# Will this change to a Trainium2 kernel pass its check?

The kernel runs 3 model parts in a row (retnet, hunyuan, clip) on the 8 cores of one Trainium2 chip. It is written with Tile and Bass and kept as a source tree under src/, which a build step joins into one file. The check builds it, runs it in the instruction-level simulator with the race detector on, and compares the outputs with a reference. The source before the change passes.

## The change

~~~diff
--- a/src/clip/attention.py
+++ b/src/clip/attention.py
@@ -41,7 +41,7 @@
     width = sum(2 * r.n for _, r in runs)
     groups = [[h] for h in pair] if s.n == P else [list(pair)]
     per_group = 1 + (width > 512)
-    arrivals = [("k", l, c.name) for c in CHUNKS[:ch.index + 1]]
+    arrivals = [("k", l, c.name) for c in CHUNKS[:ch.index + 1]] + ["finished" if ch.index else ("landed", 3)]
     yield Cost(
         ("pe", mm(width, len(pair))), join=pair == PAIRS[0], bank="s", banks=len(groups) * per_group, hold=1,
         room=("smask", len(groups), 2), needs=arrivals, rank=2)
@@ -90,7 +90,7 @@
     L.plan.later(Cost(("dve", 0.1 + (tiles - cut) * cols * 0.0006), rank=2, sets=("pt", l, ch.name, pair)),
                  lambda: nc.vector.tensor_copy(pt[:, cut:], ps[:, cut:]))
     yield Cost(("pe", mm(cols, tiles) * 1.15), bank="mm", rank=2,
-               needs=[("pt", l, ch.name, pair)] + [("v", l, c.name) for c in CHUNKS[:ch.index + 1]])
+               needs=[("pt", l, ch.name, pair), "free"] + [("v", l, c.name) for c in CHUNKS[:ch.index + 1]])
     rows = HD * len(pair)
     values = []
     for c, r in runs:
--- a/src/clip/layer.py
+++ b/src/clip/layer.py
@@ -2,6 +2,7 @@
 from src.common.handover import stores
 from src.common.planner import Cost
 from src.clip.attention import attend
+from src.hunyuan.config import NT
 from src.clip.config import CHUNKS, GROUP, LAYERS
 from src.clip.exchanges import RINGS, RINGS_KV, all_gather, open_exchanges, scatter_partials, send_cost, swap
 from src.clip.ffn import ffn_down, ffn_up
@@ -66,8 +67,10 @@
 def open_up(L):
     yield Cost(("pool", 0.1), needs=[("recv", 1)])
     open_exchanges(L)
-    yield Cost(("pool", 1.0), needs=[("recv", 5)], sets="free")
-    clear_heads(L)
+    yield Cost(("pool", 0.3))
+    clear_heads(L, ["kown_a"])
+    yield Cost(("pool", 0.8), needs=[("made", NT - 1)], sets="free")
+    clear_heads(L, [f"{name}_{ch.name}" for ch in CHUNKS for name in ("kown", "mix") if name + ch.name != "kowna"])
 def strands(L, before, handover):
     first = [("stores", stores(handover)), ("rows", normalise_rows(L)), ("open", open_up(L))]
     ahead = [("w", weight_strand(L), -9), *((*s, -8) for s in first), *((*s, -7) for s in before(L))]
--- a/src/clip/loads.py
+++ b/src/clip/loads.py
@@ -67,7 +67,7 @@
             depth = DEPTH[name][l]
             for m in range(MT):
                 last = {"sets": (f"w_{name}", l), "lag": 2.0} if m == MT - 1 else {}
-                needs = [] if m else used(name, l - 1) or ["free"]
+                needs = [] if m else used(name, l - 1) or [("sent", NT - 1)]
                 if name == "down" and not l and not m:
                     needs = [(e, ch.name) for e in ("residual", "normed") for ch in CHUNKS] + [("stored", NT - 1)]
                 yield Cost(("dma", 0.33 / RATE[depth]), needs=needs, **last)
--- a/src/clip/norm.py
+++ b/src/clip/norm.py
@@ -38,7 +38,7 @@
     L.nc.gpsimd.tensor_tensor(x[:], x[:], along(L.col(name, l), 2, ch.own), op=ALU.add)
 def reduce_partials(L, ch, which, sums, last=False):
     ident, cols = L.ident[:], MT * ch.own
-    yield Cost(("pe", mm(cols)), bank="t", keep=True, rank=1)
+    yield Cost(("pe", mm(cols)), bank="t", keep=True, rank=1, needs=["settled"])
     x, part, recv = L.t[f"x_{ch.name}"], L.t[f"part_{ch.name}"], L.t[f"recv{which}_{ch.name}"]
     ps = L.bank("t", [P, MT, ch.own])
     own = part[:, bass.ds(L.rank_pe, 1), :, :].rearrange("p o m t -> p (o m) t")
--- a/src/clip/plan.py
+++ b/src/clip/plan.py
@@ -63,14 +63,14 @@
     L.nc.gpsimd.memset(L.tile("w_o", "w_o", [P, 3, DIM], BF)[HD:P, 2, :], 0.0)
 def head_tiles(L):
     for ch in CHUNKS:
+        first = ch is CHUNKS[0]
         for name in ("q", "kown", "mix"):
-            L.tile("heads", f"{name}_{ch.name}", [P, 3, ch.n], BF)
+            L.tile("heads_a" if first and name != "mix" else "heads", f"{name}_{ch.name}", [P, 3, ch.n], BF)
         if ch.n == P:
-            L.tile("heads", f"vown_{ch.name}0", [P, QKV], BF)
-def clear_heads(L):
-    for ch in CHUNKS:
-        for name in ("kown", "mix"):
-            L.nc.gpsimd.memset(L.t[f"{name}_{ch.name}"][HD:P, 2, :], 0.0)
+            L.tile("vown_a" if first else "heads", f"vown_{ch.name}0", [P, QKV], BF)
+def clear_heads(L, names):
+    for name in names:
+        L.nc.gpsimd.memset(L.t[name][HD:P, 2, :], 0.0)
 def v_tiles(L, ch, s, l):
     i = ch.subs.index(s)
     if s.n == P:
--- a/src/clip/project.py
+++ b/src/clip/project.py
@@ -8,9 +8,10 @@
 def attention_input(L, ch, l):
     return L.t[f"ha_{ch.name}" if l else f"h0_{ch.name}"]
 def line_up(L, ch, l):
-    yield Cost(("pool", 0.1 + MT * ch.n / 1200), join=True, rank=2)
+    first = ch is CHUNKS[0] and not l
+    yield Cost(("pool", 0.1 + MT * ch.n / 1200), join=True, rank=2, needs=[] if first else ["free"])
     h = attention_input(L, ch, l)
-    hv = L.chunk_tile("hid", "hv", ch, [P, MT, ch.n], BF)
+    hv = L.chunk_tile("hv_a" if first else "hid", "hv", ch, [P, MT, ch.n], BF)
     for s in ch.subs:
         src = h[:, :, :, s.at:s.at + s.own].rearrange("p r m t -> p m r t")
         dst = hv[:, :, s.q0:s.q0 + s.n].rearrange("p m (r t) -> p m r t", r=GROUP)
@@ -32,7 +33,7 @@
         L.exchanges.release(("k", l - 1, ch.name))
         L.plan.mark = nc.scalar.activation(kown[:, i, :], ps[:], ACTF.Identity, bias=L.col("b_k01", l)[:, i:i + 1])
     for i in range(2):
-        yield from project(L, ch, l, "w_k", i * P, partial(empty, i), needs=[("cols", 1), "free"])
+        yield from project(L, ch, l, "w_k", i * P, partial(empty, i), needs=[("cols", 1)] + ["free"] * (ch is not CHUNKS[0]))
     if l:
         if ch is CHUNKS[0]:
             yield Cost(("dve", 0.3), needs=[("w_k", l), ("w_q", l)], rank=3, sets=("w_k4", l))
--- a/src/clip/start.py
+++ b/src/clip/start.py
@@ -44,7 +44,7 @@
     L.rank_dve = rank
 def first_residual(L, ch):
     no = ch.own
-    yield Cost(("pe", 0.4 * len(ch.tiles)), bank="t", rank=6, needs=[("landed", ch.tiles[-1])])
+    yield Cost(("pe", 0.4 * len(ch.tiles)), bank="t", rank=6, needs=[("landed", ch.tiles[-1]), "free"])
     ps = L.bank("t", [P, MT, no])
     for m in range(MT):
         cols = slice(m * P, (m + 1) * P)
--- a/src/common/memory.py
+++ b/src/common/memory.py
@@ -75,14 +75,17 @@
 48384   25600  clip.w_up             clip.start        clip.layers
 73984   12800  clip.h                hunyuan.down      clip.layers
 86784   1920   clip.recv_c           hunyuan.down      clip.layers
-88704   6400   clip.norm             clip.start        clip.layers
+92544  2560   clip.hv_a             hunyuan.down      clip.start
+88704  6400   clip.norm             clip.layers       clip.layers
 95328   2560   clip.voth             hunyuan.down      clip.layers
 98272   7680   clip.w_o              hunyuan.up        clip.layers
 105952  7680   clip.recv             hunyuan.down      clip.layers
 113632  25600  clip.w_down           clip.layers       clip.layers
 139232  19456  clip.softmax          clip.start        clip.layers
 160096  15360  clip.yall             hunyuan.up        clip.layers
-176992  7040   clip.heads            clip.start        clip.layers
+175456 1536   clip.heads_a          hunyuan.down      clip.layers
+211680 1152   clip.vown_a           hunyuan.down      clip.layers
+176992 7040   clip.heads            clip.start        clip.layers
 184032  3200   clip.x                clip.start        clip.layers
 187232  6400   clip.hid              clip.start        clip.layers
 193888  5120   clip.koth             hunyuan.down      clip.layers
--- a/src/hunyuan/ffn.py
+++ b/src/hunyuan/ffn.py
@@ -32,7 +32,7 @@
     ps = L.bank("gate", [P, 4, 128])
     for i in range(GATE_TILES):
         product(L, ps[:, i, :], [(L.m5[:, i, j:j + 1].to_broadcast([P, 128]), L.ident[:]) for j in range(2)])
-    L.gsl, (_, at) = L.keep("gsl", [P, SL]), own_features(L, L.nc.scalar)
+    _, at = own_features(L, L.nc.scalar)
     L.nc.scalar.copy(L.gsl[:], rows(ps[:])[:, bass.ds(at, SL)])
 @scoped
 def residual_rows(L):
--- a/src/hunyuan/layer.py
+++ b/src/hunyuan/layer.py
@@ -151,21 +151,31 @@
         up_second(L, ht)
     L.handover = Handover(L, "handover.second", NT, SL)
     L.down_block = L.handover.open([f"{n}{tt}" for n in ("recv", "rows") for tt in range(NT)], also=L.recv)
+SPARE = NT - 1
 def down(L, host):
     for tt in range(NT):
+        if tt == SPARE:
+            yield Cost(("pe", 0.0))
+            host.plan.phase(0)
         part = L.part.next()
         for i, cols in enumerate(DOWN_COLS):
-            last = {"sets": ("recv", tt), "lag": 4.5 + tt} if i == len(DOWN_COLS) - 1 else {}
-            yield Cost(("pe", 0.0029 * (cols.stop - cols.start)), bank="mm", rank=1)
+            ends = i == len(DOWN_COLS) - 1
+            yield Cost(("pe", 0.0029 * (cols.stop - cols.start)), bank="mm", rank=6 if tt == SPARE else 1,
+                       sets=("made", tt) if ends else None)
             d = down_matmul(L, host, tt, cols)
-            host.plan.later(Cost(("act", 0.6), rank=1, **last), partial(down_empty, L, tt, d, part, cols))
+            host.plan.later(Cost(("act", 0.6), rank=1, sets=("recv", tt) if ends else None, lag=4.5 + min(tt, 3)),
+                            partial(down_empty, L, tt, d, part, cols))
+            if ends:
+                host.plan.later(Cost(("pool", 0.0), rank=1, sets=("sent", tt)), lambda: None)
 def finish(L, host):
     for tt in range(NT):
         yield Cost(("pe", 0.75), bank="t", needs=[("recv", tt)], rank=0)
         total = down_sum(L, host, tt)
         host.plan.later(Cost(("dve", 0.8), sets=("landed", tt), lag=5.0, rank=0), partial(down_finish, L, tt, total))
+        if tt == SPARE:
+            host.plan.later(Cost(("dve", 0.0), sets="finished", rank=0), lambda: None)
     yield Cost(("pool", 0.0), join=True)
     L.stream.hold(L.recv)
-    yield Cost(("pool", 0.1), needs=[("v", 0, "a")])
+    yield Cost(("pool", 0.1), needs=[("v", 0, "b")], sets="settled")
     L.handover.all_sent()
 
--- a/src/hunyuan/plan.py
+++ b/src/hunyuan/plan.py
@@ -19,7 +19,7 @@
 def constants(L):
     L.ones = filled(L.nc.vector, L.keep("ones", [P, 512], BF), 1.0)
     L.eps = filled(L.nc.vector, L.keep("eps", [P, 1]), EPS)
-    L.modT = L.keep("modT", [P, 66])
+    L.modT, L.gsl = L.keep("modT", [P, 66]), L.keep("gsl", [P, SL])
 def head_tiles(L):
     nc = L.nc
     L.qT, L.kT = (L.take("qkv", n, [P, 2, T], BF) for n in ("qT", "kT"))
~~~

## Review

The change adds pool placements in src/common/memory.py and changes planner events. The question for this look: how does memory.py define placements, lifetimes and the neighbours of clip.hv_a, clip.heads_a and clip.vown_a?

~~~text
$ cat -n src/common/memory.py | sed -n '1,80p'
1	STAGES = (
2	    "retnet.start retnet.attention retnet.ffn retnet.down retnet.more retnet.last "
3	    "hunyuan.qkv hunyuan.attention hunyuan.query hunyuan.cross hunyuan.up hunyuan.down clip.start clip.layers"
4	).split()
5	END = 212832
6	PLAN = """
7	0       256    ident                 retnet.start      clip.layers
8	
9	256     9632   retnet.keep           retnet.start      retnet.last
10	9888    24672  retnet.xts            retnet.start      retnet.last
11	34560   56320  retnet.proj           retnet.start      retnet.attention
12	34560   36864  retnet.ffn            retnet.ffn        retnet.last
13	90880   20480  retnet.right          retnet.start      retnet.attention
14	72544   64     retnet.y_stats        retnet.ffn        retnet.last
15	86624   2048   retnet.hid            retnet.ffn        retnet.last
16	88704   8256   retnet.x1             retnet.ffn        retnet.down
17	96960   8256   retnet.x1_late        retnet.ffn        retnet.more
18	105216  2048   retnet.hidT           retnet.ffn        retnet.last
19	111360  576    retnet.small          retnet.start      retnet.last
20	111936  7264   retnet.turned         retnet.start      retnet.down
21	119200  11328  retnet.early          retnet.start      retnet.ffn
22	130528  16384  retnet.w_o            retnet.start      retnet.ffn
23	146912  16384  retnet.w_up           retnet.start      retnet.more
24	163296  24576  retnet.landing        retnet.start      retnet.attention
25	187872  24576  retnet.landing_late   retnet.start      retnet.ffn
26	
27	107264  3264   own_rows              retnet.down       hunyuan.qkv
28	186176  26112  handover.first        retnet.down       hunyuan.qkv
29	113632  16896  handover.second       hunyuan.down      clip.start
30	
31	256     33728  hunyuan.heads         hunyuan.qkv       hunyuan.cross
32	33984   384    hunyuan.rstd          hunyuan.cross     hunyuan.up
33	34560   13824  hunyuan.text          hunyuan.qkv       hunyuan.attention
34	34560   11072  hunyuan.own           hunyuan.query     hunyuan.up
35	45632   2112   hunyuan.x2tok         hunyuan.query     hunyuan.down
36	72608  5632   hunyuan.w_o_mid       hunyuan.attention hunyuan.query
37	174912 11264  hunyuan.w_o_first     retnet.ffn        hunyuan.query
38	194624 14080  hunyuan.w_o_late      hunyuan.attention hunyuan.query
39	48384   16896  hunyuan.w_up          hunyuan.cross     hunyuan.up
40	65280   8448   hunyuan.part          hunyuan.up        hunyuan.down
41	79360   8448   hunyuan.residual      hunyuan.query     hunyuan.up
42	71424   1120   hunyuan.bias_rows     retnet.down       retnet.last
43	79360   7040   hunyuan.z             retnet.last       hunyuan.qkv
44	88672   8288   hunyuan.qkv           retnet.more       hunyuan.attention
45	97280   15936  hunyuan.scores        hunyuan.attention hunyuan.attention
46	88992   17856  hunyuan.cross         hunyuan.query     hunyuan.cross
47	88992   1408   hunyuan.down          hunyuan.up        hunyuan.down
48	208736  2112   hunyuan.o             hunyuan.down      hunyuan.down
49	96160   2112   hunyuan.xb            hunyuan.up        hunyuan.up
50	106848  4608   hunyuan.up            hunyuan.up        hunyuan.up
51	113632  5632   hunyuan.w_mod2        retnet.more       hunyuan.qkv
52	119264  11264  hunyuan.norm          retnet.down       hunyuan.qkv
53	113632  16896  hunyuan.w_mod345      hunyuan.attention hunyuan.query
54	113632  16896  hunyuan.gathered      hunyuan.cross     hunyuan.up
55	130528  12672  hunyuan.keep          retnet.down       hunyuan.down
56	143200  16896  hunyuan.hT            retnet.last       hunyuan.qkv
57	163296  11616  hunyuan.w_qkv         retnet.ffn        hunyuan.qkv
58	143200  30976  hunyuan.w_co          hunyuan.attention hunyuan.cross
59	107264 2112   hunyuan.mixT          hunyuan.query     hunyuan.query
60	143200  16896  hunyuan.recv          hunyuan.down      hunyuan.down
61	72608  11264  hunyuan.w_mod01       retnet.ffn        retnet.down
62	48384  22528  hunyuan.w_cq          hunyuan.attention hunyuan.query
63	186176 8448   hunyuan.w_cq_late     hunyuan.attention hunyuan.query
64	208736  2112   hunyuan.x1b           hunyuan.query     hunyuan.query
65	176992  16896  hunyuan.w_down        hunyuan.up        hunyuan.down
66	199520  9216   hunyuan.hid           hunyuan.up        hunyuan.down
67	
68	256     20480  clip.w_qkv            hunyuan.up        clip.layers
69	20736   2560   clip.masks            hunyuan.up        clip.layers
70	23296   2048   clip.small            hunyuan.up        clip.layers
71	25344   6400   clip.part             hunyuan.down      clip.layers
72	31744   2240   clip.first            hunyuan.up        clip.start
73	33984   10240  clip.normed           hunyuan.down      clip.start
74	33984   14208  clip.mlp              clip.layers       clip.layers
75	48384   25600  clip.w_up             clip.start        clip.layers
76	73984   12800  clip.h                hunyuan.down      clip.layers
77	86784   1920   clip.recv_c           hunyuan.down      clip.layers
78	88704   6400   clip.norm             clip.start        clip.layers
79	95328   2560   clip.voth             hunyuan.down      clip.layers
80	98272   7680   clip.w_o              hunyuan.up        clip.layers
~~~

Lines 1 to 80 of memory.py give byte offset, size, first stage and last stage of pools; clip.hv_a (92544, 2560) lies in the last part of the old clip.norm. The question for this look: what else sits near 175456 and 211680, and how are stages and overlaps enforced?

~~~text
$ cat -n src/common/memory.py | sed -n '81,160p'
81	105952  7680   clip.recv             hunyuan.down      clip.layers
82	113632  25600  clip.w_down           clip.layers       clip.layers
83	139232  19456  clip.softmax          clip.start        clip.layers
84	160096  15360  clip.yall             hunyuan.up        clip.layers
85	176992  7040   clip.heads            clip.start        clip.layers
86	184032  3200   clip.x                clip.start        clip.layers
87	187232  6400   clip.hid              clip.start        clip.layers
88	193888  5120   clip.koth             hunyuan.down      clip.layers
89	199520  7680   clip.y                clip.start        clip.layers
90	207200  4480   clip.norm2            clip.start        clip.layers
91	"""
92	BANKS = """
93	retnet.v       0 7 6 0 0 0
94	retnet.g       5 4 3 2 2 6
95	retnet.qk      2 1 2 6 1 3
96	retnet.pre     0 5
97	retnet.st      2 7 1 7 5 7 2 4
98	retnet.mix     0 4 5 3 4 1
99	retnet.mixT    5 3 4 6 6 0
100	retnet.o       1 7 5 7 6 7
101	retnet.x1      5 3 2 3 2 7
102	retnet.u       4 5
103	retnet.hidT    1 6 6 6 6 6
104	retnet.d       0 1 2 3
105	retnet.sum     7
106	
107	hunyuan.cond   7
108	hunyuan.mod    7 7 3
109	hunyuan.bqkv   6
110	hunyuan.heads  7
111	hunyuan.vec    6
112	hunyuan.turn   0 1 2
113	hunyuan.qk     3 4
114	hunyuan.v      5 6
115	hunyuan.turnqk 7
116	hunyuan.max    0 1 2 3 4 5 0 1 2 0 1 5
117	hunyuan.half   0 1
118	hunyuan.exp    2 4
119	hunyuan.row    7
120	hunyuan.pv     6
121	hunyuan.text   0 1
122	hunyuan.kv     4 5
123	hunyuan.textk  6
124	hunyuan.xown   1 2
125	hunyuan.mix    3
126	hunyuan.o      0 1 2
127	hunyuan.cq     0 1
128	hunyuan.cqn    2
129	hunyuan.cs     3 4 7 3 0 1 4 7
130	hunyuan.cturn  5
131	hunyuan.cpv    6
132	hunyuan.mix2   2
133	hunyuan.co     0 1 7
134	hunyuan.mean   3
135	hunyuan.var    4
136	hunyuan.gate   5
137	hunyuan.bup    7
138	hunyuan.up     0 1 2 3 4 5
139	hunyuan.x2     6 7
140	hunyuan.warm   6 7 6 6 6 6
141	
142	clip.mm        0 1 2
143	clip.s         3 4
144	clip.t         6 7 5
145	"""
146	AREAS = {name: (int(lo), int(size), STAGES.index(a), STAGES.index(b))
147	         for lo, size, name, a, b in (line.split() for line in PLAN.splitlines() if line)}
148	TURNS = {kind: [int(b) for b in banks] for kind, *banks in (line.split() for line in BANKS.splitlines() if line)}
149	def check():
150	    for name, (lo, size, a, b) in AREAS.items():
151	        assert 0 <= lo and lo + size <= END and lo % 32 == 0 and a <= b, name
152	        for other, (lo2, size2, a2, b2) in AREAS.items():
153	            apart = lo + size <= lo2 or lo2 + size2 <= lo or b < a2 or b2 < a
154	            assert other == name or apart, (name, other)
155	    assert all(0 <= b < 8 for banks in TURNS.values() for b in banks)
~~~

The check in lines 149 to 155 of memory.py asks that any two PLAN rows be apart in bytes or in stages; the new rows share no bytes with another row in their stages. The question for this look: where in src/clip/plan.py are the heads, vown and other tiles made?

~~~text
$ cat -n src/clip/plan.py | sed -n '1,80p'
1	from src.common.arena import Tenant
2	from src.common.machine import Layer
3	from src.common.memory import TURNS
4	from src.common.names import BF, F32, P
5	from src.common.planner import Planner
6	from src.clip.config import CHUNKS, DIES, DIM, GROUP, HD, LAYERS, MT, QKV, RUNS, VECTORS
7	SCRATCH = {
8	    "fn_stats": ("first", [P, 24], F32, 2), "fn_mv": ("first", [P, 2], F32, 2),
9	    "fn_rstd": ("first", [P, 1], F32, 2),
10	    "smask": ("softmax", [P, 640], F32, 4), "rowmax": ("softmax", [P, 8], F32, 8),
11	    "tanh": ("mlp", [P, 512], F32, 2), "up_z": ("mlp", [P, 512], F32, 2),
12	}
13	def chunk_scratch(ch):
14	    own, row = [P, MT, ch.own], [P, ch.own]
15	    keys, live, turned = ((256, 4, 512), (512, 4, 1024), (640, 2, 640))[ch.index]
16	    return {
17	        "normed": ("normed", [P, DIM], BF, 2), "probs": ("softmax", [P, keys], BF, live),
18	        "pt": ("mlp", [P, turned], BF, 1), "x_out": ("mlp", own, BF, 1),
19	        "ln_c": ("norm", own, F32, 1), "ln_cg": ("norm", own, F32, 1),
20	        "ln_x": ("norm2", own, BF, 1), "ln_sq": ("norm2", own, BF, 1),
21	        **{n: ("norm2", row, F32, 1) for n in ("ln_var", "rs_y", "rs_r", "rs_p")},
22	    }
23	QKV_PLACES = {"w_k": 0, "w_v": 6400, "w_q": 12800}
24	class Clip(Layer):
25	    def __init__(self, m, ins, out):
26	        super().__init__(m, Tenant(m.arena, "clip"), ins, out)
27	        self.t = {}
28	        self.w, self.vec, self.copied = {}, {}, {}
29	        rotations = {kind: len(TURNS["clip." + kind]) for kind in ("mm", "s", "t")}
30	        rotations |= {name: SCRATCH[name][-1] for name in ("smask", "tanh")}
31	        self.plan = Planner(rotations, m.nc.named_scope)
32	        ring = lambda name, area, *how: self.mem.ring(area, name, *how)
33	        self.rings = {name: ring(name, *how) for name, how in SCRATCH.items()}
34	        for ch in CHUNKS:
35	            own = {name: how for name, how in chunk_scratch(ch).items() if name != "normed" or ch.name != "c"}
36	            self.rings |= {(name, ch.name): ring(name, *how) for name, how in own.items()}
37	        self.rings["normed", "c"] = self.rings["normed", "a"]
38	    def tile(self, area, name, shape, dtype, offset=None):
39	        how = (area, name, shape, dtype)
40	        self.t[name] = self.take(*how) if offset is None else self.at(*how, offset)
41	        return self.t[name]
42	    def chunk_tile(self, area, name, ch, shape, dtype):
43	        return self.tile(area, f"{name}_{ch.name}", shape, dtype, (0, 2560, 5120)[ch.index])
44	    def col(self, name, l):
45	        table, _, count = VECTORS[name]
46	        return self.vec[table][name][:, l * count:(l + 1) * count]
47	    def scratch(self, name, ch=None, shape=None):
48	        return self.rings[(name, ch.name) if ch else name].next(shape)
49	def stream_tiles(L):
50	    for ch in CHUNKS:
51	        for which in "am":
52	            L.tile("h", f"h{which}_{ch.name}", [P, GROUP, MT, ch.own], BF)
53	            L.tile("recv_c" if ch.name == "c" else "recv", f"recv{which}_{ch.name}", [P, GROUP - 1, MT, ch.own], BF)
54	        for l in range(LAYERS):
55	            L.tile("koth", f"koth{l}_{ch.name}", [P, 3, ch.n], BF)
56	            if ch.n == P:
57	                L.tile("voth", f"voth{l}_{ch.name}0", [P, QKV], BF)
58	    for l in range(LAYERS):
59	        L.tile("koth", f"v_tail{l}", [P, QKV], BF)
60	    yall = L.tile("yall", "yall", [P, len(RUNS), DIES, DIM], BF)
61	    for run in range(len(RUNS)):
62	        L.nc.gpsimd.memset(yall[:, run].rearrange("p d f -> p (d f)").bitcast(F32), 0.0)
63	    L.nc.gpsimd.memset(L.tile("w_o", "w_o", [P, 3, DIM], BF)[HD:P, 2, :], 0.0)
64	def head_tiles(L):
65	    for ch in CHUNKS:
66	        for name in ("q", "kown", "mix"):
67	            L.tile("heads", f"{name}_{ch.name}", [P, 3, ch.n], BF)
68	        if ch.n == P:
69	            L.tile("heads", f"vown_{ch.name}0", [P, QKV], BF)
70	def clear_heads(L):
71	    for ch in CHUNKS:
72	        for name in ("kown", "mix"):
73	            L.nc.gpsimd.memset(L.t[f"{name}_{ch.name}"][HD:P, 2, :], 0.0)
74	def v_tiles(L, ch, s, l):
75	    i = ch.subs.index(s)
76	    if s.n == P:
77	        return L.t[f"vown_{ch.name}{i}"][:], L.t[f"voth{l}_{ch.name}{i}"][:], False
78	    return L.t[f"v_tail{l}"][0:HD, :], L.t[f"v_tail{l}"][HD:P, :], True
79	def weight_tile(L, name, l):
80	    shape = {"w_q": [P, MT, QKV + HD], "w_k": [P, MT, QKV], "w_v": [P, MT, QKV]}.get(name, [P, MT, DIM])
~~~

The question for this look: what do the down and sum helpers of src/hunyuan/ffn.py read and write, and which engine does each use?

~~~text
$ cat -n src/hunyuan/ffn.py | sed -n '20,99p'
20	    nc.vector.tensor_reduce(L.bup[:], bps[:], AXX, ALU.add)
21	    nc.vector.tensor_tensor(L.bup[:], L.bup[:], L.vec["b_up"], ALU.add)
22	GATE_TILES = 3
23	def own_features(L, engine):
24	    core = L.m.index(engine)
25	    return core * KT // 8 - core // 7, (core * KT % 8) * (SL // KT) + core // 7 * 128
26	def split_gate(L):
27	    L.m5 = L.keep("m5", [P, GATE_TILES, 2], BF)
28	    first, _ = own_features(L, L.nc.vector)
29	    two_parts(L, L.m5, L.modT[:, bass.ds(first + 3 * KT, GATE_TILES)])
30	@scoped
31	def own_gate(L):
32	    ps = L.bank("gate", [P, 4, 128])
33	    for i in range(GATE_TILES):
34	        product(L, ps[:, i, :], [(L.m5[:, i, j:j + 1].to_broadcast([P, 128]), L.ident[:]) for j in range(2)])
35	    L.gsl, (_, at) = L.keep("gsl", [P, SL]), own_features(L, L.nc.scalar)
36	    L.nc.scalar.copy(L.gsl[:], rows(ps[:])[:, bass.ds(at, SL)])
37	@scoped
38	def residual_rows(L):
39	    gb = L.keep("gb5", [P, KT])
40	    L.nc.vector.tensor_tensor(gb[:], L.modT[:, 3 * KT:4 * KT], L.vec["b_down"], ALU.mult)
41	    xb = L.take("xb", "xb", [P, KT, OWN], BF)
42	    L.nc.vector.tensor_tensor(xb[:], L.x2T[:], spread(gb[:], OWN), ALU.add)
43	    for m0, m1 in ((0, 6), (6, KT)):
44	        tp = L.bank("x2", [P, 8, 128], BF)
45	        turn(L, [(tp[0:OWN, m - m0, :], xb[:, m, :]) for m in range(m0, m1)])
46	        L.nc.scalar.copy(L.x2rows[:, 128 * m0:128 * m1], rows(tp[0:OWN, 0:m1 - m0, :]))
47	    L.cross_block.send(L.x2tok[:], L.x2rows[:], "x2tok", rearrange="R (t j) (S n) -> S (R j) t n", sizes={"j": 16, "n": SL})
48	def _up_term(L, hf, ht, kt):
49	    return L.wup.row(kt)[:, 128 * ht:128 * ht + 128], L.cAll[hf][:, :, kt, :]
50	def _up_finish(L, up, hf, ht):
51	    u = L.u3.next()
52	    L.nc.vector.tensor_tensor(u[:], up[:], L.rall[:, :, HALF * hf:HALF * hf + HALF], ALU.mult)
53	    dst = L.hid[:, ht, 3 * hf:3 * hf + 3, :].rearrange("p i (r j) -> p r i j", r=8)
54	    L.nc.scalar.activation(dst, u[:].rearrange("p r (i j) -> p r i j", j=16), ACTF.Gelu_apprx_tanh, bias=L.bup[:, ht:ht + 1])
55	@scoped
56	def up_first(L, meanwhile):
57	    ups = [L.bank("up", [P, 8, HALF]) for _ in range(HT)]
58	    for kt in range(KT):
59	        for ht in range(HT):
60	            product(L, ups[ht][:], [_up_term(L, 0, ht, kt)], opens=kt == 0, closes=kt == KT - 1)
61	    meanwhile()
62	    for ht in range(HT):
63	        _up_finish(L, ups[ht], 0, ht)
64	@scoped
65	def up_second(L, ht):
66	    _up_finish(L, summed(L, "up", [P, 8, HALF], [_up_term(L, 1, ht, kt) for kt in range(KT)]), 1, ht)
67	DOWN_COLS = slice(0, 512), slice(512, 1024), slice(1024, D)
68	@scoped
69	def down_matmul(L, host, tt, cols):
70	    n, d = cols.stop - cols.start, host.bank("mm", [P, 512])
71	    product(L, d[:, 0:n], [(L.hid[:, ht, tt, :], L.wdn.row(ht)[:, cols]) for ht in range(HT)])
72	    return d
73	@scoped
74	def down_empty(L, tt, d, part, cols):
75	    L.nc.scalar.copy(part[:, cols], d[:, 0:cols.stop - cols.start])
76	    if cols is DOWN_COLS[-1]:
77	        L.down_block.send(L.recv[tt][:], part[:], f"recv{tt}", rearrange="R p (S n) -> S p R n", sizes={"n": SL})
78	@scoped
79	def down_sum(L, host, tt):
80	    return summed(host, "t", [P, SL], [(L.ident[:], L.recv[tt][:, c, :]) for c in range(8)])
81	@scoped
82	def down_finish(L, tt, total):
83	    o, gated = L.o.next(), L.gated.next()
84	    L.nc.vector.tensor_tensor(gated[:], total[:], L.gsl[:], ALU.mult)
85	    L.nc.vector.tensor_tensor(o[:], gated[:], L.x2tok[:, tt, :], ALU.add)
86	    L.handover.send(tt, o[:], f"rows{tt}")
~~~

Line 35 of hunyuan/ffn.py took gsl late in keep. The question for this look: what do Handover and open in src/common/handover.py wait on and send?

~~~text
$ cat -n src/common/handover.py | sed -n '1,80p'
1	from src.common.exchange import open_block
2	from src.common.names import BF, CORES, F32, P, U16
3	from src.common.planner import Cost
4	from src.common.tiles import rows
5	GROUP = 128
6	MOMENTS = 8
7	def group_of(ap, g, groups):
8	    at = g % groups * GROUP
9	    return ap[:, g // groups, at:at + GROUP].bitcast(BF)
10	class Handover:
11	    def __init__(self, L, area, tiles, cols, groups=0):
12	        self.L, self.sources, self.tiles, self.cols, self.per = L, [], tiles, cols, groups
13	        self.slot, self.dtype = ([groups * (GROUP + MOMENTS)], U16) if groups else ([cols], BF)
14	        self.landed = [L.take(area, f"rows{b}", [P, CORES, *self.slot], self.dtype) for b in range(tiles)]
15	    def open(self, names, also=()):
16	        self.block = open_block(self.L, [*also, *self.landed], [*names, "sent"])
17	        return self.block
18	    def send(self, b, src, name):
19	        self.block.share(self.landed[b][:], src, name, sent="sent")
20	        self.sources.append(src)
21	    def add_moments(self, src, stats):
22	        for g in range(self.per):
23	            self.L.nc.vector.bn_stats(out=stats[:, 6 * g:6 * g + 6], in_=src[:, GROUP * g:GROUP * g + GROUP].bitcast(BF))
24	        self.L.nc.vector.tensor_copy(
25	            out=src[:, self.cols:].bitcast(F32).rearrange("p (n w) -> p n w", w=2),
26	            in_=stats.rearrange("p (n w) -> p n w", w=3)[:, :, 1:3])
27	    def merge_moments(self, b, mv, triples, groups):
28	        half = 2 * self.per
29	        cores = triples.shape[1] // (3 * half)
30	        self.L.nc.vector.tensor_copy(
31	            out=triples.rearrange("p (r n w) -> p r n w", n=half, w=3)[:, :, :, 1:3],
32	            in_=self.landed[b][:, 0:cores, self.cols:].bitcast(F32).rearrange("p r (n w) -> p r n w", w=2))
33	        self.L.nc.vector.bn_aggr(out=mv, in_=triples[:, 0:6 * groups])
34	    def columns(self, b):
35	        return self.landed[b][:, :, 0:self.cols].bitcast(BF)
36	    def all_sent(self):
37	        self.block.all_sent("sent", len(self.sources), self.sources)
38	    def rows(self, b, n):
39	        return rows(self.landed[b][:])[:, 0:n]
40	    def store(self, b):
41	        sp, out = self.L.nc.sync, self.L.out[b * P:(b + 1) * P, :].rearrange("t (c d) -> t c d", c=CORES)
42	        sp.dma_start(out=out, in_=self.columns(b), cond=self.L.m.index(sp) == 0)
43	def stores(handover):
44	    for b in range(handover.tiles):
45	        yield Cost(("dma", 0.1), needs=[("landed", b)], sets=("stored", b))
46	        handover.store(b)
47	        handover.L.stream.hold([handover.landed[b]])
~~~

Among the hazards are softmax against recv and keep, mlp against normed and x2tok, w_up against part, norm scratch against hv_a, and the clearing order of heads. The question for this look: which tiles does src/clip/start.py use in first_residual and normalise_rows, and in which areas?

~~~text
$ cat -n src/clip/start.py | sed -n '1,80p'
1	import numpy as np
2	import concourse.bass as bass
3	from src.common.names import ALU, BF, F32, P
4	from src.common.norms import affine, normalised, rsqrt_act
5	from src.common.planner import Cost, act
6	from src.common.products import product
7	from src.common.stream import Load
8	from src.common.tiles import filled
9	from src.clip.config import BLK, CHUNKS, DIES, DIM, EPS, GROUP, HD, MASKED, MT
10	def causal_masks():
11	    out = []
12	    for n in (128, 64):
13	        q, key = np.arange(n)[:, None], np.arange(n)[None, :]
14	        both = []
15	        for die in range(DIES):
16	            own = q >= key
17	            other = q // BLK + die > key // BLK
18	            both.append(np.where(np.concatenate([own, other], 1), 0.0, MASKED))
19	        out.append(np.stack(both).astype(np.float32))
20	    return out
21	def mask_load(L):
22	    mask = L.tile("masks", "mask_run", [P, 512 + P], F32)
23	    m128, m64 = causal_masks()
24	    both = np.concatenate([m128, np.concatenate([m64, m64], 1)], 2)
25	    table = L.nc.inline_tensor(both, name="masks")
26	    die = L.m.index(L.nc.sync) // GROUP
27	    return Load(mask[:, 256:512 + P], table[bass.ds(die, 1), :, :].rearrange("o q k -> (o q) k"))
28	def make_constants(L):
29	    dve, tile = L.nc.vector, L.tile
30	    die, rank = dve.snap(L.m.index(dve) // GROUP), dve.snap(L.m.index(dve) % GROUP)
31	    L.t["ones"] = filled(dve, tile("small", "ones", [P, P], BF), 1.0)
32	    filled(dve, tile("small", "eps", [P, 1], F32), EPS)
33	    table = filled(dve, tile("small", "picks", [P, 3, HD], BF), 0.0)
34	    blocks = L.ident[:].rearrange("p (j g t) -> p g j t", g=DIES, t=BLK)
35	    picked = blocks[:, bass.ds(die, 1)].rearrange("p o j t -> p (o j) t")
36	    dve.tensor_copy(table[:, 1, :].rearrange("p (j t) -> p j t", t=BLK), picked)
37	    L.die_pick, flat = table[:, 1, :], table[:].rearrange("p a t -> p (a t)")
38	    L.own_pick = {}
39	    for n, i in ((P, 0), (P, 1), (HD, 0)):
40	        own = n // GROUP
41	        L.own_pick[n, i] = tile("small", f"own{n}_{i}", [P, own], BF)
42	        dve.tensor_copy(L.own_pick[n, i][:], flat[:, bass.ds(rank * own + HD * (1 - i), own)])
43	    dve.memset(L.t["mask_run"][:, 0:256], 0.0)
44	    L.rank_dve = rank
45	def first_residual(L, ch):
46	    no = ch.own
47	    yield Cost(("pe", 0.4 * len(ch.tiles)), bank="t", rank=6, needs=[("landed", ch.tiles[-1])])
48	    ps = L.bank("t", [P, MT, no])
49	    for m in range(MT):
50	        cols = slice(m * P, (m + 1) * P)
51	        product(L, ps[:, m, :], [(L.rows(tt, DIM)[:, cols], L.own_pick[ch.n, i][:]) for i, tt in enumerate(ch.tiles)])
52	    x = L.tile("x", f"x_{ch.name}", [P, MT, no], F32)
53	    L.plan.later(Cost(("act", act(MT * no)), rank=6, sets=("residual", ch.name)), lambda: L.nc.scalar.copy(x[:], ps[:]))
54	def normalise_rows(L):
55	    nc, L.normed = L.nc, {}
56	    for ch in CHUNKS:
57	        for tt in ch.tiles:
58	            yield Cost(("dve", 0.85), needs=[("landed", tt)], rank=4)
59	            rows = L.rows(tt, DIM)
60	            stats, mv, rstd = (L.scratch(name)[:] for name in ("fn_stats", "fn_mv", "fn_rstd"))
61	            row_stats(L, stats, rows, range(2))
62	            yield Cost(("dve", 1.2), join=True, rank=4)
63	            row_stats(L, stats, rows, range(2, 4))
64	            nc.vector.bn_aggr(out=mv, in_=stats)
65	            L.plan.later(Cost(("act", 0.5), rank=4, sets=("moments", tt)),
66	                         lambda rstd=rstd, mv=mv: rsqrt_act(L, rstd, mv[:, 1:2], 1.0, L.t["eps"][:]))
67	            free = [("normed", CHUNKS[0].name)] if ch is CHUNKS[-1] else []
68	            yield Cost(("dve", 0.6), needs=[("moments", tt), *free], rank=4, sets=("rows", tt))
69	            if tt == CHUNKS[-1].tiles[-1]:
70	                nc.scalar.preload_act_table_set("exp_and_others")
71	            L.normed[tt] = L.scratch("normed", ch)
72	            normalised(L, L.normed[tt][:], rows, mv[:, 0:1], rstd)
73	def row_stats(L, stats, rows, quarters):
74	    for i in quarters:
75	        n = DIM // 4
76	        L.nc.vector.bn_stats(out=stats[:, 6 * i:6 * i + 6], in_=rows[:, n * i:n * i + n])
77	def first_norm(L, ch):
78	    for m in range(MT):
79	        last = {"sets": ("normed", ch.name)} if m == MT - 1 else {}
80	        on_act = ch is CHUNKS[0] or m % 2 == 1
~~~

The question for this look: where does src/clip/attention.py take rowmax, probs and pt, and which events come before each?

~~~text
$ cat -n src/clip/attention.py | sed -n '30,109p'
30	        dve.tensor_scalar(
31	            sm[0:rows, :512], main[:], -QK_SCALE, -MASKED, op0=ALU.mult, op1=ALU.min,
32	            accum_out=mx[0:rows, 0:1],
33	        )
34	        dve.tensor_tensor_reduce(
35	            sm[0:rows, 512:width], tail[:], mask[0:rows, 512:], scale=-QK_SCALE,
36	            scalar=mx[0:rows, 0:1], op0=ALU.add, op1=ALU.min, accum_out=mx[0:rows, 1:2],
37	        )
38	    return sm
39	def scores(L, ch, l, pair, s, done):
40	    nc, runs = L.nc, key_runs(ch, s)
41	    width = sum(2 * r.n for _, r in runs)
42	    groups = [[h] for h in pair] if s.n == P else [list(pair)]
43	    per_group = 1 + (width > 512)
44	    arrivals = [("k", l, c.name) for c in CHUNKS[:ch.index + 1]]
45	    yield Cost(
46	        ("pe", mm(width, len(pair))), join=pair == PAIRS[0], bank="s", banks=len(groups) * per_group, hold=1,
47	        room=("smask", len(groups), 2), needs=arrivals, rank=2)
48	    banks = []
49	    for heads in groups:
50	        rows = s.n * len(heads)
51	        main = L.bank("s", [rows, min(width, 512)])
52	        banks.append((main, L.bank("s", [rows, width - 512]) if width > 512 else None))
53	    key_products(L, ch, l, s, groups, banks, runs)
54	    stats, tiles = L.scratch("rowmax", shape=[P, 4, len(groups)]), []
55	    rows = s.n * len(groups[0])
56	    def minima():
57	        tiles.extend(masked_minimum(L, rows, width, main, tail, stats[:, :, g]) for g, (main, tail) in enumerate(banks))
58	    def weights():
59	        for g, (heads, sm) in enumerate(zip(groups, tiles)):
60	            pr, mx = L.scratch("probs", ch), stats[0:rows, :, g]
61	            exponents(L, pr[0:rows, :width], sm[0:rows, :width], bias=mx[:, 1:2], scale=-1.0, total=mx[:, 2:3])
62	            done.append((pr, heads, rows, width // P))
63	    n = len(groups)
64	    L.plan.later(Cost(("dve", n * dve(width, 0.1 * per_group)), rank=2), minima)
65	    L.plan.later(Cost(("act", n * act(width, 0.28)), rank=2, sets=("exp", l, ch.name, pair)), weights)
66	    yield Cost(("dve", 0.28 + width / 2300), needs=[("exp", l, ch.name, pair)], rank=2)
67	    nc.vector.reciprocal(stats[0:rows, 3, :], stats[0:rows, 2, :])
68	    probs = [pr[0:rows, :width] for pr, *_ in done]
69	    nc.vector.tensor_scalar(probs[0], probs[0], stats[0:rows, 3, 0:1], None, op0=ALU.mult)
70	    if n > 1:
71	        L.plan.later(
72	            Cost(("act", act(width, 0.15)), rank=2, sets=("probs", l, ch.name, pair)),
73	            lambda: nc.scalar.activation(probs[1], probs[1], ACTF.Copy, scale=stats[0:rows, 3, 1:2]))
74	    else:
75	        L.plan.later(Cost(("dve", 0.0), rank=2, sets=("probs", l, ch.name, pair)), lambda: None)
76	def mix(L, ch, l, pair, s, done):
77	    nc, mixed, runs = L.nc, L.t[f"mix_{ch.name}"], key_runs(ch, s)
78	    tiles = sum(2 * r.n for _, r in runs) // P
79	    cols = s.n * len(pair)
80	    cut = tiles // 2 if cols * tiles > 512 else 0
81	    yield Cost(("pe", mm(cols, tiles) * 1.15), bank="t", needs=[("probs", l, ch.name, pair)], rank=2)
82	    ps = L.bank("t", [P, tiles, cols], BF)
83	    pt = L.scratch("pt", ch, [P, tiles, cols])
84	    at = 0
85	    for pr, heads, rows, _ in done:
86	        turn(L, [(ps[:, kt, at:at + rows], pr[0:rows, kt * P:(kt + 1) * P]) for kt in range(tiles)])
87	        at += rows
88	    if cut:
89	        L.plan.later(Cost(("act", act(cut * cols, 0.1)), rank=2), lambda: nc.scalar.copy(pt[:, 0:cut], ps[:, 0:cut]))
90	    L.plan.later(Cost(("dve", 0.1 + (tiles - cut) * cols * 0.0006), rank=2, sets=("pt", l, ch.name, pair)),
91	                 lambda: nc.vector.tensor_copy(pt[:, cut:], ps[:, cut:]))
92	    yield Cost(("pe", mm(cols, tiles) * 1.15), bank="mm", rank=2,
93	               needs=[("pt", l, ch.name, pair)] + [("v", l, c.name) for c in CHUNKS[:ch.index + 1]])
94	    rows = HD * len(pair)
95	    values = []
96	    for c, r in runs:
97	        own, oth, half = v_tiles(L, c, r, l)
98	        values += [L.t[f"v_tail{l}"][:]] if half else [own, oth]
99	    terms = [(values[kt][:, pair[0] * HD:pair[0] * HD + rows], pt[:, kt, :]) for kt in range(tiles)]
100	    out = summed(L, "mm", [rows, cols], terms)
101	    bias = L.col("b_v4", l) if pair == PAIRS[-1] else L.col("b_v01", l)[:, pair[0] // 2:pair[0] // 2 + 1]
102	    moved = []
103	    def move(i):
104	        half = slice(i * HD, (i + 1) * HD)
105	        src = out[half, i * s.n:(i + 1) * s.n].rearrange("p (r t) -> p r t", r=GROUP)
106	        dst = slots_of(mixed[half, pair[0] // 2, :], s)
107	        if i:
108	            beside(L, nc.vector.tensor_scalar(dst, src, bias[half], None, op0=ALU.add), moved[0])
109	        else:
~~~

The question for this look: which scratch do layer_norm, add_bias and reduce_partials take in src/clip/norm.py?

~~~text
$ cat -n src/clip/norm.py | sed -n '1,80p'
1	import concourse.bass as bass
2	from src.common.names import ACTF, ALU, P
3	from src.common.norms import SCALE, centred, feature_sum, rsqrt_dve
4	from src.common.planner import Cost, act, dve, mm
5	from src.common.products import product
6	from src.clip.config import DIM, EPS, GROUP, MT, VECTORS, along
7	def layer_norm(L, ch, l, which, sums):
8	    nc, no = L.nc, ch.own
9	    cols = MT * no
10	    x, h = L.t[f"x_{ch.name}"], L.t[f"h{'am'[which]}_{ch.name}"]
11	    gain, bias = L.col(("g_a", "g_m")[which], l), L.col(("b_a", "b_m")[which], l)
12	    yield Cost(("pe", 0.35), bank="t", hold=1, needs=[("copied", sums)], rank=1)
13	    xb, ps, c, sq = L.copied[ch.name], L.bank("t", [P, no]), L.scratch("ln_c", ch), L.scratch("ln_sq", ch)
14	    feature_sum(L, ps[:], L.t["ones"], [xb[:, m, :] for m in range(MT)])
15	    L.plan.later(Cost(("dve", dve(cols * 1.2)), needs=[("added", sums)], rank=1),
16	                 lambda: centred(L, c[:], along(ps[:], 1, MT), x[:], DIM))
17	    L.plan.later(Cost(("act", act(cols)), rank=1), lambda: nc.scalar.activation(sq[:], c[:], ACTF.Square))
18	    yield Cost(("pe", 0.35), join=True, bank="t", rank=1)
19	    ps2 = L.bank("t", [P, no])
20	    feature_sum(L, ps2[:], L.t["ones"], [sq[:, m, :] for m in range(MT)])
21	    var, y, r, p = (L.scratch(name, ch)[:] for name in ("ln_var", "rs_y", "rs_r", "rs_p"))
22	    rstd = y
23	    def deviation():
24	        nc.vector.tensor_scalar(var, ps2[:], 1.0 / DIM, EPS, op0=ALU.mult, op1=ALU.add)
25	        rsqrt_dve(L, var, y, r, p)
26	    L.plan.later(Cost(("dve", 8 * dve(no, 0.14)), rank=1), deviation)
27	    yield Cost(("pool", 0.1 + cols / 500), rank=1)
28	    cg = L.scratch("ln_cg", ch)
29	    nc.gpsimd.tensor_tensor(cg[:], c[:], along(gain, 2, no), op=ALU.mult)
30	    yield Cost(("dve", 2 * dve(cols * 1.1)), join=True, rank=1)
31	    nc.vector.scalar_tensor_tensor(cg[:], along(rstd, 1, MT), SCALE, cg[:], op0=ALU.mult, op1=ALU.mult)
32	    L.exchanges.release(("h", ch.name))
33	    own = h[:, bass.ds(L.rank_dve, 1), :, :].rearrange("p o m t -> p (o m) t")
34	    L.plan.mark = nc.vector.tensor_tensor(own, cg[:], along(bias, 2, no), op=ALU.add)
35	def add_bias(L, ch, l, name):
36	    yield Cost(("pool", 0.1 + MT * ch.own / 500), join=True, rank=4, needs=[("cols", VECTORS[name][0])])
37	    x = L.t[f"x_{ch.name}"]
38	    L.nc.gpsimd.tensor_tensor(x[:], x[:], along(L.col(name, l), 2, ch.own), op=ALU.add)
39	def reduce_partials(L, ch, which, sums, last=False):
40	    ident, cols = L.ident[:], MT * ch.own
41	    yield Cost(("pe", mm(cols)), bank="t", keep=True, rank=1)
42	    x, part, recv = L.t[f"x_{ch.name}"], L.t[f"part_{ch.name}"], L.t[f"recv{which}_{ch.name}"]
43	    ps = L.bank("t", [P, MT, ch.own])
44	    own = part[:, bass.ds(L.rank_pe, 1), :, :].rearrange("p o m t -> p (o m) t")
45	    product(L, ps[:], [(ident, own)], closes=False)
46	    yield Cost(("pe", mm(cols, GROUP - 1)), join=True, needs=[sums], rank=1)
47	    product(L, ps[:], [(ident, recv[:, j]) for j in range(GROUP - 1)], opens=False)
48	    def copy():
49	        xb = L.copied[ch.name] = L.scratch("x_out" if last else "ln_x", ch)
50	        L.nc.vector.tensor_tensor(xb[:], x[:], ps[:], op=ALU.add)
51	    L.plan.later(Cost(("dve", dve(cols)), free=last, rank=1, sets=("copied", sums)), copy)
52	    if not last:
53	        L.plan.later(Cost(("dve", dve(cols)), free=True, rank=1, sets=("added", sums)),
54	                     lambda: L.nc.vector.tensor_tensor(x[:], x[:], ps[:], op=ALU.add))
~~~

The question for this look: how does src/common/exchange.py send, count and pin a source such as part, and what does all_sent wait on?

~~~text
$ cat -n src/common/exchange.py | sed -n '1,80p'
1	from contextlib import ExitStack
2	from src.common.names import CHIP
3	from src.common.tiles import rows, slots
4	RING, STREAMS = 36, 4
5	class Exchange:
6	    def __init__(self, m):
7	        self.m, self.scope, self.opened = m, ExitStack(), 0
8	        m.stack.push(self.scope)
9	    def open(self, landing, names, **how):
10	        self.scope.close()
11	        how = dict(stream=f"turn{self.opened % STREAMS}" if self.opened else "first") | how
12	        cc = self.scope.enter_context(self.m.tc.collective(
13	            replica_groups=CHIP, sems=len(names) if self.opened else RING, shared_outs=[t[:] for t in landing], **how))
14	        self.opened += 1
15	        return Block(self.m, cc, names)
16	def open_block(L, landing, names, **how):
17	    return L.m.exchange.open(landing, names.split() if isinstance(names, str) else names, **how)
18	class Block:
19	    def __init__(self, m, cc, names):
20	        self.m, self.cc = m, cc
21	        self.slots = dict(zip(names, list(cc.sems)[-len(names):]))
22	    def share(self, dst, src, name, **how):
23	        self.send(slots(dst), rows(src), name, repeat="R p f -> S p R f", **how)
24	    def send(self, dst, src, name, sent=None, alone=False, **how):
25	        slot, local = self.slots[name], self.slots.get(sent)
26	        inc = self.cc.remote_dma_broadcast_einops(dst, src, remote_sem=slot, local_sem=local, **how)
27	        self.cc.wait_inc(slot, inc, acquire=[dst], block_collective=alone)
28	        self.trigger = self.cc.last_trigger
29	    def all_sent(self, sent, n, sources):
30	        inc = self.m.nc.gpsimd.remote_dma_broadcast_local_sem_inc
31	        self.cc.wait_inc(
32	            self.slots[sent], n * inc, acquire_for_writing=[t[:] for t in sources], block_collective=True)
~~~

The lines of plan.py and attention.py show pt of chunk a at 33984 + 2 x 2048 + 2 x 2048 = 42176, inside area clip.normed, and the first mix step has no wait on free. The question for this look: when does first_norm read the normed rows of chunk b, and at what rank?

~~~text
$ cat -n src/clip/start.py | sed -n '76,110p'
76	        L.nc.vector.bn_stats(out=stats[:, 6 * i:6 * i + 6], in_=rows[:, n * i:n * i + n])
77	def first_norm(L, ch):
78	    for m in range(MT):
79	        last = {"sets": ("normed", ch.name)} if m == MT - 1 else {}
80	        on_act = ch is CHUNKS[0] or m % 2 == 1
81	        evacuate = ("act", 0.4) if on_act else ("dve", 0.3)
82	        yield Cost(("pe", 0.07 * len(ch.tiles)), bank="mm", needs=[("rows", ch.tiles[-1])], rank=4)
83	        if m == 0:
84	            h = L.chunk_tile("part", "h0", ch, [P, GROUP, MT, ch.own], BF)
85	            gain, bias = L.t["first_cols"][:, 0], L.t["first_cols"][:, 1]
86	        ps = L.bank("mm", [P, ch.n])
87	        for i, tt in enumerate(ch.tiles):
88	            product(L, ps[:, HD * i:HD * (i + 1)], [(L.normed[tt][:, m:m + MT * (P - 1) + 1:MT], L.die_pick)])
89	        def move(m=m, on_act=on_act, src=ps[:].rearrange("p (r t) -> p r t", r=GROUP)):
90	            one = affine(L, on_act, h[:, :, m, :], src, gain[:, m:m + 1], bias[:, m:m + 1])
91	            if not on_act:
92	                L.plan.mark = one
93	        L.plan.later(Cost(evacuate, rank=4, **last), move)
94	def first_gain_loads(L):
95	    raw = L.tile("first", "first_raw", [P, 2, MT], BF)
96	    return [Load(raw[:, i, :], L.ins[n][0].rearrange("(p m) -> p m", m=MT), "small") for i, n in enumerate(("g_a", "b_a"))]
97	def spread_first_gains(L):
98	    L.nc.vector.tensor_copy(L.tile("small", "first_cols", [P, 2, MT], F32)[:], L.t["first_raw"][:])
~~~

The question for this look: what does lib say about block_collective and pending waits?

~~~text
$ grep -rnE 'block_collective|alternate_barrier_sems|acquire_for_writing' lib/concourse
(library or docs, not printed)
~~~

The grep pointed to lib/concourse/tile.py lines 607 to 806 for waits and source holds. The question for this look: how are the source of a send and its later writers ordered, given that w_up lies over hunyuan.part?

~~~text
$ cat -n lib/concourse/tile.py | sed -n '600,679p'
(library or docs, not printed)
~~~

The tile.py lines say that a send without a local slot gets a completion semaphore tracked by Tile, while one with a local slot needs a local wait. What remains open is the plan's exact timing around pt of chunk a and the fine order of some Pool waits. The question for the check: does the changed kernel pass?

## Verdict

1. The change delays the last down tile (5), drops the need for free from chunk a's k projection, moves free, adds made, sent, settled and finished, and adds the areas clip.hv_a, clip.heads_a and clip.vown_a.
2. w_down (176992 to 193888) formerly lay under heads, x and hid. The k projection needed free, but first_residual (x) and line_up (hid) did not. Now heads_a (175456 to 176992), hv_a and vown_a lie outside it; mix_a's writes, x and the hid tiles of b and c need free, which follows made 5.
3. Softmax from 139232 meets hunyuan.recv. Chunk a ends at 139232 + 10240 + 256 + 2048 = 151776, so it touches recv tiles 0 to 3 (recv 4 starts at 154464); landed 3 covers them, finished covers b and c.
4. gsl is read by the last down_finish. It now comes right after modT, likely well below 139232 in keep; the whole order of keep was not read.
5. o (208736) lies under norm2. all_sent now precedes settled, which reduce_partials needs before ln_x. norm over hv_a also follows settled.
6. w_up meets hunyuan.part. Its load follows sent 5, and the part sends have no local slot, so Tile tracks their completion.
7. Weightiest: pt of chunk a (42176 to 43200) lies in normed of b (second tile 41664 to 44224), with no explicit wait. first_norm of b follows landed 3, pt follows the k exchange, scores and exponents; the plan likely puts pt later. This stays open, weighed as small.
8. Waits show no cycle in the lines read. Passes.

Forecast: passes.

## The check

~~~text
tile_stack_retnet_hunyuan_clip_b.py: 50 modules, 3155 lines
Relative error of output 0 in the simulator: 4.580e-03
Relative error of output 1 in the simulator: 5.369e-03
Relative error of output 2 in the simulator: 6.714e-03
1 passed
~~~

## What the pass rests on

The check passed, with relative errors up to 6.714e-03. The weightiest guard seems to be the need for made 5 before the later clear_heads, which writes over hunyuan.w_down. The question for this look: which lines of docs say what Tile does when a tile at a given offset is written while an overlapping older tile is still to be read?

~~~text
$ grep -rnE 'offset=|overlap|tile slot|released' docs
(library or docs, not printed)
~~~

The question for this look: which lines of lib/concourse/tile.py describe tiles placed with offset and the waits on overlapping tiles?

~~~text
$ grep -rnE 'offset=|overlap|tile slot' lib/concourse/tile.py
(library or docs, not printed)
~~~

The grep in docs pointed to 02-tile.md lines 48 to 61, on hand-placed tiles; the grep in tile.py gave nothing on placed tiles. The question for this look: what becomes of an older overlapping tile that is read after the newer tile's first write?

~~~text
$ cat -n docs/trainium-docs/programming-models/02-tile.md | sed -n '44,68p'
(library or docs, not printed)
~~~

By lines 48 to 62 of 02-tile.md, the first write of a tile holds until earlier-written tiles on its bytes, hand-placed ones included, have been used for the last time. By the docstring in tile.py, it tracks nothing about the completion of a send with a local slot. The question for this try: does the kernel still pass when finish no longer waits for the row sends of o?

The row sends in src/common/handover.py read the o tiles under the local slot sent, whose completion Tile does not track; all_sent, which the change places before settled, is the wait that guards them. clip.norm2 (207200 + 4480 = 211680) lies over hunyuan.o (208736 to 210848). Without all_sent no wait seen so far orders these reads before the writes of norm2 tiles that share their bytes, so the race detector should report a data race on o against norm2.

~~~diff
--- a/src/hunyuan/layer.py
+++ b/src/hunyuan/layer.py
@@ -177,5 +177,5 @@
     yield Cost(("pool", 0.0), join=True)
     L.stream.hold(L.recv)
     yield Cost(("pool", 0.1), needs=[("v", 0, "b")], sets="settled")
-    L.handover.all_sent()
+    pass
 
~~~

Data race: the race detector should stop the run with a RaceCondition between a row send's read of an o tile and a write of a clip.norm2 scratch tile, likely in the first layer norm.

~~~text
tile_stack_retnet_hunyuan_clip_b.py: 50 modules, 3155 lines
E   concourse.bass_interp.WorkerRaceCondition: Worker process crashed during simulation: 1 (exit code 1), 2 (exit code 1), 3 (exit code 1), 4 (exit code 1), 5 (exit code 1), 6 (exit code 1), 7 (exit code 1), 8 (exit code 1)
E   Worker 1 raised bass_rust.RaceCondition: Single-core race (core 0)
E   WRITE(rs_y_1032_8779) without proper synchronization with prior op READ(o_864_5238) that updates collective_16_88 to 112, but this WRITE only waited on collective_16_88 >= 16. The prior op reads the source of core 0's remote-DMA group 57: 8 of 8 directions arrived; core 0 semaphore 156: arrival value 18, this WRITE is ordered after 16; core 3 semaphore 156: arrival value 32, this WRITE is ordered after 16; core 7 semaphore 156: arrival value 32, this WRITE is ordered after 16; core 4 semaphore 156: arrival value 32, this WRITE is ordered after 16; core 1 semaphore 156: arrival value 32, this WRITE is ordered after 16; core 6 semaphore 156: arrival value 32, this WRITE is ordered after 16; core 2 semaphore 156: arrival value 32, this WRITE is ordered after 16; core 5 semaphore 156: arrival value 32, this WRITE is ordered after 16 (semaphore values counted in increments since the start of the program).
E   Prior Instruction I-5242 :  PL RemoteDMABroadcastHostgenTriggerAnt wait:S[DVE_88]>=424 out=[dt.bfloat16@rows5_740_4596_set:[[1408, 128], [1, 1408]]] in=[dt.bfloat16@o_864_5238_set:[[176, 128], [1, 176]]] contiguous_bytes=352 remote_sem=156 remote_sem_name=collective_15_88 local_sem_update=SyncUpdate(sync_type='semaphore', id=157, ant_name='collective_16_88', update_mode='sem-add-imm', update_value=16, update_reg=None) src_stride_d=0 src_stride_i=262144 src_stride_j=0 dst_stride_s=352 dst_stride_i=262144 dst_stride_j=0 dim_i=128 dim_j=1 dst_shared=False cce=0 cce_dtype=0 replica_group_size=8 port_peer_only=False  layer=timed_kernel/finish_123/hunyuan_ffn__down_finish5
E   Current Instruction I-8805 : DVE TensorScalarPtr wait:S[DVE_88]>=510 out=[dt.int32@rs_y_1032_8779_set:[[32, 128], [1, 32]]] in=[dt.int32@ln_var_1031_8778_set:[[32, 128], [1, 32]], -0.5, 1597465647] op0=AluOpType.mult reverse0=False op1=AluOpType.add reverse1=False apply_transpose=False is_tensor_scalar_addr=False is_scalar_tensor_tensor=False is_tensor_tensor_scan=False negate_second_output=False  update:S[DVE_88]++1 layer=timed_kernel/b_387
E   Prior READ AP: PhysicalAccessPattern(ap=[[176, 128], [1, 176]], offset=0, dtype=dt.bfloat16, dynamic_ap_info=None, memref='o_864_5238', memsetref='o_864_5238_set', shape_register=None, bass_ap=None)
E   Current WRITE AP: PhysicalAccessPattern(ap=[[32, 128], [1, 32]], offset=0, dtype=dt.int32, dynamic_ap_info=None, memref='rs_y_1032_8779', memsetref='rs_y_1032_8779_set', shape_register=None, bass_ap=None)
E   Shadow view of prior READ:3635
E   Shadow view of current WRITE:4290
E   Prior Instruction Traceback:
E     File "test_sim_stack_retnet_hunyuan_clip_b.py", line 1161, in test_tile_stack_retnet_hunyuan_clip_b
E       _rtest()
E     File "test_sim_stack_retnet_hunyuan_clip_b.py", line 867, in test_tile_stack_retnet_hunyuan_clip_b
E       _ret = tile_stack_retnet_hunyuan_clip_b_kernel(tc, ins, outs)
E     File "src/main.py:24, in tile_stack_retnet_hunyuan_clip_b_kernel
E       schedule__third_layer(H, C)
E     File "src/schedule.py:38, in schedule__third_layer
E       clip_layer__both_layers(C, before(H), before(common_dry__Dry()), H.handover)
E     File "src/clip/layer.py:82, in clip_layer__both_layers
E       L.plan.run(lambda: clip_layer__strands(L, before, handover), lambda plan: clip_layer__strands(common_dry__Dry(plan=plan, rank_pe=0, rank_dve=0), dry_before, tiles))
E     File "src/common/planner.py:207, in run
E       links[o.place, o.step][o.link][1]()
E     File "src/common/order.py:20, in step
E       return fn(L, *args, **kw)
E     File "src/hunyuan/ffn.py:86, in hunyuan_ffn__down_finish
E       L.handover.send(tt, o[:], f"rows{tt}")
E     File "src/common/handover.py:19, in send
E       self.block.share(self.landed[b][:], src, name, sent="sent")
E     File "src/common/exchange.py:23, in share
E       self.send(common_tiles__slots(dst), common_tiles__rows(src), name, repeat="R p f -> S p R f", **how)
E     File "src/common/exchange.py:26, in send
E       inc = self.cc.remote_dma_broadcast_einops(dst, src, remote_sem=slot, local_sem=local, **how)
E     File "concourse/tile.py", line 989, in remote_dma_broadcast_einops
E     File "concourse/bass.py", line 830, in remote_dma_broadcast_einops
E   Current Instruction Traceback:
E     File "test_sim_stack_retnet_hunyuan_clip_b.py", line 1161, in test_tile_stack_retnet_hunyuan_clip_b
E       _rtest()
E     File "test_sim_stack_retnet_hunyuan_clip_b.py", line 867, in test_tile_stack_retnet_hunyuan_clip_b
...
E     File "src/common/norms.py:35, in common_norms__rsqrt_dve
E       dve.tensor_scalar(y.bitcast(common_names__I32), v.bitcast(common_names__I32), -0.5, common_norms__MAGIC, op0=common_names__ALU.mult, op1=common_names__ALU.add)
E   caused by RuntimeError: in instruction I-8805: OpDebugInfo(OpDebugInfoData { op_name: None, tensorizer_id: None, filename: Some("tile_stack_retnet_hunyuan_clip_b.py"), lineno: Some(1660), bass_funcname: Some("common_norms__rsqrt_dve"), kernel_name: Some("test_tile_stack_retnet_hunyuan_clip_b:timed_kernel/b_387"), 
E   (The other workers' errors are in this exception's `raised`, and on stderr.)
1 failed
~~~

## Why

The changed kernel passed. One guard it keeps is `L.handover.all_sent()` in `finish` of src/hunyuan/layer.py, which waits on the slot "sent" for the row sends that read the `o` tiles. clip.norm2 covers all of hunyuan.o. The change moves this wait from ("v", 0, "a") to ("v", 0, "b") and makes `reduce_partials` need "settled". With `all_sent` alone removed, worker 1 raised a RaceCondition: the DVE write of `rs_y`, a norm2 tile, against the read of `o` by the row send from `down_finish5`. That run isolates the wait itself; no run isolates "settled", the need for ("made", NT - 1), the new areas or the place of `gsl`. In these runs, reusing the bytes of `o` held with the wait for its row sends and raced without it.

Read before the verdict: src/common/memory.py:1-80, src/common/memory.py:81-160, src/clip/plan.py:1-80, src/hunyuan/ffn.py:20-99, src/common/handover.py:1-80, src/clip/start.py:1-80, src/clip/attention.py:30-109, src/clip/norm.py:1-80, src/common/exchange.py:1-80, src/clip/start.py:76-110, lib/concourse/tile.py:600-679.
